# Will this change to a Trainium2 kernel pass its check?

The kernel runs 3 model parts in a row (pe, gru, lumina) on the 8 cores of one Trainium2 chip. It is written with Tile and Bass and kept as a source tree under src/, which a build step joins into one file. The check builds it, runs it in the instruction-level simulator with the race detector on, and compares the outputs with a reference. The source before the change passes.

## The change

~~~diff
--- a/src/gru/output.py
+++ b/src/gru/output.py
@@ -1,5 +1,5 @@
 from src.common.names import P
-from src.gru.config import FIRST_BLOCK, KC, SEQ, UNITS
+from src.gru.config import FIRST_BLOCK, KC, SEQ
 def rows(k, g, first, steps, bank, free, out):
     nc, sb = k.nc, k.sb
     n, x0 = steps * SEQ, SEQ * (FIRST_BLOCK + first)
@@ -9,6 +9,7 @@
     k.pe.after(k.dve, g.compact[first + steps - 1])
     for i in range(8):
         k.stream.wait(k.pe, f"g_w_o{i}")
+    marks = []
     for at, width in ((0, 512), (512, 256)):
         cols = slice(at, at + width)
         for c in range(KC):
@@ -17,6 +18,7 @@
         for c in range(at // P, (at + width) // P):
             nc.tensor.matmul(ps[:, c * P : (c + 1) * P], lhsT=sb.pe_y0[:, c, x0 : x0 + n], rhs=sb.k_ident[:, :], start=False, stop=False)
         inst = nc.tensor.matmul(ps[:, cols], lhsT=sb.k_ones[0:1, 0:n], rhs=sb.g_b_o[:, cols], start=False, stop=True)
-    k.act.after(k.pe, k.pe.mark(inst))
-    return k.act.mark(nc.scalar.copy(out[0:n], ps[:, 0:UNITS]))
+        k.act.after(k.pe, k.pe.mark(inst))
+        marks.append(k.act.mark(nc.scalar.copy(out[0:n, cols], ps[:, cols])))
+    return marks
 
--- a/src/lumina/enter.py
+++ b/src/lumina/enter.py
@@ -12,12 +12,13 @@
     copier.after(k.pe, k.pe.mark(inst))
     copy = k.nc.scalar.copy if copier is k.act else k.nc.vector.tensor_copy
     return copier.mark(copy(out.rearrange("p c t -> p (c t)"), ps))
-def norm_and_send(k, g, rows_mark):
+def norm_and_send(k, g, rows_marks):
     nc, sb = k.nc, k.sb
     y = sb.g_y1[0:32, 1]
-    k.dve.after(k.act, rows_mark)
-    for i in range(2):
-        inst = nc.vector.bn_stats(sb.v_st[0:32, 0, i], y[:, 384 * i : 384 * i + 384])
+    rows_mark = rows_marks[1]
+    for i, cols in enumerate((slice(0, 512), slice(512, 768))):
+        k.dve.after(k.act, rows_marks[i])
+        inst = nc.vector.bn_stats(sb.v_st[0:32, 0, i], y[:, cols])
     k.dve.chain(inst)
     stats = k.dve.mark(nc.vector.bn_aggr(sb.v_mv[0:32, 0], sb.v_st[0:32, 0].rearrange("p a b -> p (a b)")))
     rs = sb.v_rs[0:32, 0:1]
--- a/src/pe/attention.py
+++ b/src/pe/attention.py
@@ -23,7 +23,7 @@
         k.dve.after(*s.max_ring.read[s.max_ring.count - 1])
         mark = k.dve.mark(nc.vector.reduce_max(out=m, in_=sb.pe_m2[:, h, 0:tiles], axis=AXIS.X))
         s.rows[job] = softmax.max_rows(k, m, mark, tiles, s.max_ring, sb.pe_qa[64:65, h, t0 : t0 + n])
-    return [lambda t=t, i=i: unit(t, i) for t in range(tiles) for i in range(2)] + [finish]
+    return [lambda t=t, i=i: unit(t, i) for i in range(2) for t in range(tiles)] + [finish]
 def score(k, s, job, t):
     sb, (j, h) = k.sb, job
     _, _, t0, n, _, _ = CHUNKS[j]
@@ -58,15 +58,23 @@
     if h == 1:
         k.pool.after(k.dve, s.divided[job])
         k.x.scatter(f"mix{j}", sb.pe_mixall[:, :, own : own + each], sb.pe_mix[:, :, own : own + each])
-def run(k, p):
+def begin(k, p):
     s = State()
+    s.maxes = [call for job in JOBS for call in max_units(k, s, job)]
+    k.pe.after(k.dve, p.turns[1, 1].done)
+    k.pe.after(k.pool, p.blank)
+    for which in range(2):
+        k.pe.after(k.act, p.raw[2, which])
+    for _ in range(4):
+        s.maxes.pop(0)()
+    return s
+def run(k, p, s):
     k.pe.after(k.dve, p.values[len(CHUNKS) - 1])
-    k.pe.after(k.pool, p.blank)
     tables.use(k, tables.ATTENTION)
-    maxes = [call for job in JOBS for call in max_units(k, s, job)]
+    maxes = s.maxes
     units = [(job, t) for job in JOBS for t in range(TILES)]
     later = {}
-    for _ in range(9 + LEAD):
+    for _ in range(9 - 4 + LEAD):
         maxes.pop(0)()
     for i in range(len(units) + 2 + LATER[-1]):
         if i < len(units):
--- a/src/pe/first.py
+++ b/src/pe/first.py
@@ -1,5 +1,5 @@
 from src.common import rope, tables
-from src.pe import norm, project
+from src.pe import attention, norm, project
 from src.pe.config import CHUNKS, TILES, by_block
 PRODUCTS = {5: 0, 9: 1, 11: 2}
 ANGLES = {6: 0, 8: 1, 10: 2}
@@ -42,6 +42,8 @@
             project.raw(k, p, i, CHUNKS[i][3], marks[i])
         if t == 8:
             p.blank = blank(k)
+        if t == 12:
+            s = attention.begin(k, p)
     k.norms, p.last, p.angles = n, marks[2][2], angles.copied
-    return p
+    return p, s
 
--- a/src/pe/layer.py
+++ b/src/pe/layer.py
@@ -28,7 +28,7 @@
     loads.x[TILES - 1].done(k.sp)
     for key, out, in_ in (*load.output_weights(k), *load.up_weights(k), *load.down_weights(k)[:4]):
         k.stream.push(key, out, in_)
-    projected = first.run(k, loads)
+    projected, s = first.run(k, loads)
     k.sp.after(k.dve, projected.turns[2, 1].done)
     load.own_rows(k, loads.own)
     for key, out, in_ in load.down_weights(k)[4:]:
@@ -38,7 +38,7 @@
     k.pe.after(k.act, projected.angles)
     k.cols = vectors.turn(k, loads.late, project.BANK_SPARE)
     silu = mod.condition(k, (k.pool, k.cols))
-    s = attention.run(k, projected)
+    attention.run(k, projected, s)
     warm(k, 5, 12)
     mod_loads = lumina_load.mod_weights(k)
     k.x.arrived(k.sp, "mix2")
--- a/src/schedule.py
+++ b/src/schedule.py
@@ -29,8 +29,8 @@
         lumina.heads(k, angles.mark, ones)
         y0.arrived(k, k.sp)
     with passage(k, "middle", plan.MIDDLE_USE, (y1,)):
-        y1.send(k, 64, 32, sb.g_y1[0:32, 1], (k.act, late))
-        first = early()
+        y1.send(k, 64, 32, sb.g_y1[0:32, 1], (k.act, late[1]))
+        first = early()[1]
         y1.send(k, 0, 64, sb.g_y1[0:64, 0], (k.act, first))
         k.pe.after(k.act, first)
         x2 = lumina.middle(k, x)
~~~

## Review

The change splits the GRU output copy into two parts at column 512, feeds bn_stats with uneven slices, and starts score maxima early inside first.run. What do the lines of src/pe/attention.py set for the max units, their banks and their waits?

~~~text
$ cat -n src/pe/attention.py | sed -n '1,80p'
1	from src.common import softmax, tables
2	from src.common.names import AXIS, P
3	from src.pe.config import CHUNKS, SCALE, TILES
4	PIECES = ((0, 640), (640, 640))
5	BANKS_MAX, BANKS_SCORE, BANKS_OUT = (0, 2), (4, 5), (6, 7)
6	JOBS = [(j, h) for j in range(len(CHUNKS)) for h in range(2)]
7	LEAD = 1
8	LATER = (1, 3)
9	class State:
10	    def __init__(self):
11	        self.max_ring, self.score_ring = softmax.Pass(BANKS_MAX), softmax.Pass(BANKS_SCORE)
12	        self.rows, self.scored, self.weighed, self.inverse, self.divided = {}, {}, {}, {}, {}
13	def max_units(k, s, job):
14	    sb, nc = k.sb, k.nc
15	    j, h = job
16	    _, _, t0, n, _, _ = CHUNKS[j]
17	    tiles = n // P
18	    def unit(t, i):
19	        k0, width = PIECES[i]
20	        softmax.max_unit(k, s.max_ring, sb.pe_qa[:, h, t0 + t * P : t0 + (t + 1) * P], sb.pe_ka[:, h], k0, width, sb.pe_m2[:, h, t, i : i + 1])
21	    def finish():
22	        m = sb.pe_m1[:, h, 0:tiles]
23	        k.dve.after(*s.max_ring.read[s.max_ring.count - 1])
24	        mark = k.dve.mark(nc.vector.reduce_max(out=m, in_=sb.pe_m2[:, h, 0:tiles], axis=AXIS.X))
25	        s.rows[job] = softmax.max_rows(k, m, mark, tiles, s.max_ring, sb.pe_qa[64:65, h, t0 : t0 + n])
26	    return [lambda t=t, i=i: unit(t, i) for t in range(tiles) for i in range(2)] + [finish]
27	def score(k, s, job, t):
28	    sb, (j, h) = k.sb, job
29	    _, _, t0, n, _, _ = CHUNKS[j]
30	    probs = (sb.pe_PT0, sb.pe_PT1)[h]
31	    if t == 0:
32	        k.pe.after(k.dve, s.rows[job])
33	    free = (k.pe, s.weighed.get((j - 1, h, t)))
34	    s.scored[job, t] = softmax.score_unit(k, s.score_ring, sb.pe_qa[:, h, t0 : t0 + n], sb.pe_ka[:, h, t * P : (t + 1) * P], n, SCALE, probs[:, t, 0:n], free)
35	def value(k, s, job, t):
36	    sb, (j, h) = k.sb, job
37	    n = CHUNKS[j][3]
38	    probs = (sb.pe_PT0, sb.pe_PT1)[h]
39	    if t == 0:
40	        k.pe.after(k.dve, s.divided.get((j - 1, h)))
41	    s.weighed[j, h, t] = softmax.value_unit(k, sb.bank(BANKS_OUT[h])[:, 0:n], sb.pe_va[:, t, h * P : h * P + P], probs[:, t, 0:n], s.scored[job, t], t == 0, t == TILES - 1)
42	def invert(k, s, job):
43	    sb, (j, h) = k.sb, job
44	    n = CHUNKS[j][3]
45	    mine, sums = softmax.halves(h == 1)
46	    k.act.after(k.pe, s.weighed[j, h, TILES - 1])
47	    k.act.after(k.dve, s.divided.get((j - 1, h)))
48	    k.act.chain(softmax.log(k, sb.pe_ln[mine, 0:n], sb.bank(BANKS_OUT[h])[sums, 0:n]))
49	    s.inverse[job] = k.act.mark(softmax.inverse(k, sb.pe_rl[mine, 0:n], sb.pe_ln[mine, 0:n]))
50	def divide(k, s, job):
51	    sb, (j, h) = k.sb, job
52	    _, _, _, n, each, own = CHUNKS[j]
53	    mine = softmax.halves(h == 1)[0]
54	    src = sb.bank(BANKS_OUT[h])[mine, 0:n].rearrange("p (c w) -> p c w", w=each)
55	    rec = sb.pe_rl[mine, 0:n].rearrange("p (c w) -> p c w", w=each)
56	    k.dve.after(k.act, s.inverse[job])
57	    s.divided[job] = k.dve.mark(k.nc.vector.tensor_mul(sb.pe_mix[mine, :, own : own + each], src, rec))
58	    if h == 1:
59	        k.pool.after(k.dve, s.divided[job])
60	        k.x.scatter(f"mix{j}", sb.pe_mixall[:, :, own : own + each], sb.pe_mix[:, :, own : own + each])
61	def run(k, p):
62	    s = State()
63	    k.pe.after(k.dve, p.values[len(CHUNKS) - 1])
64	    k.pe.after(k.pool, p.blank)
65	    tables.use(k, tables.ATTENTION)
66	    maxes = [call for job in JOBS for call in max_units(k, s, job)]
67	    units = [(job, t) for job in JOBS for t in range(TILES)]
68	    later = {}
69	    for _ in range(9 + LEAD):
70	        maxes.pop(0)()
71	    for i in range(len(units) + 2 + LATER[-1]):
72	        if i < len(units):
73	            score(k, s, *units[i])
74	        if maxes:
75	            maxes.pop(0)()
76	        if 2 <= i < len(units) + 2:
77	            job, t = units[i - 2]
78	            value(k, s, job, t)
79	            if t == TILES - 1:
80	                later[i + LATER[0]] = lambda job=job: invert(k, s, job)
~~~

Lines 4 to 26 show maxima in key pieces 0 to 640 and 640 to 1280, with ring banks 0 and 2; waits were in run at lines 63 and 64. Which projections are live in src/pe/first.py around t == 12?

~~~text
$ cat -n src/pe/first.py | sed -n '1,50p'
1	from src.common import rope, tables
2	from src.pe import norm, project
3	from src.pe.config import CHUNKS, TILES, by_block
4	PRODUCTS = {5: 0, 9: 1, 11: 2}
5	ANGLES = {6: 0, 8: 1, 10: 2}
6	ROTATE = {9: 0, 11: 1, 13: 2}
7	IDLE = {2: 10, 3: 3, 4: 3, 5: 3, 10: 2}
8	def blank(k):
9	    nc, sb = k.nc, k.sb
10	    k.pool.chain(nc.gpsimd.memset(sb.pe_va[:, :, 64:192], 1.0))
11	    k.pool.chain(nc.gpsimd.memset(sb.pe_qa[64:128, :, :], 0.0))
12	    return k.pool.chain(nc.gpsimd.memset(sb.pe_ka[64:128, :, :], 1.0))
13	def run(k, loads):
14	    sb = k.sb
15	    n, p, marks = norm.Norm(), project.Chunks(), {}
16	    angles = rope.Tables(sb.pe_angx, project.BANK_SPARE)
17	    tables.use(k, tables.GATES)
18	    loads.consts.done(k.pe)
19	    for t in range(TILES + 4):
20	        if t < TILES:
21	            norm.stats(k, n, t, loads.x[t])
22	            norm.rows(k, n, t)
23	        if 0 <= t - 1 < TILES:
24	            norm.scale(k, n, t - 1)
25	        if 0 <= t - 2 < TILES:
26	            k.pe.after(k.act, angles.copied)
27	            norm.turn(k, n, t - 2, (0, 1), project.BANK_SPARE, IDLE.get(t, 0))
28	        if t == 4:
29	            scaled, bias = project.fold(k, loads.qkv, loads.early)
30	        i = ANGLES.get(t)
31	        if i is not None:
32	            loads.angles.done(k.pool)
33	            c = CHUNKS[i]
34	            angles.add(k, [(sb.pe_angn[:, a, c[0] : c[0] + c[1]], by_block(out, c)) for a, out in enumerate((sb.pe_cosT, sb.pe_sinT))])
35	        i = ROTATE.get(t)
36	        if i is not None:
37	            project.turn(k, p, i, CHUNKS[i], angles.copied)
38	            project.values(k, p, i, CHUNKS[i], marks[i][2], bias)
39	        i = PRODUCTS.get(t)
40	        if i is not None:
41	            marks[i] = project.products(k, p, i, CHUNKS[i], [(k.act, n.copied[t - 2]), (k.dve, scaled)])
42	            project.raw(k, p, i, CHUNKS[i][3], marks[i])
43	        if t == 8:
44	            p.blank = blank(k)
45	    k.norms, p.last, p.angles = n, marks[2][2], angles.copied
46	    return p
~~~

Lines 4, 6 and 35 to 42 show chunk 2 products and raw at t == 11, the turn of chunk 1 at t == 11 and of chunk 2 at t == 13, so t == 12 lies between. Which banks, tiles and marks does src/pe/project.py use in those calls?

~~~text
$ cat -n src/pe/project.py | sed -n '1,80p'
1	from src.common import rope
2	from src.common.names import ACT, ALU, P
3	from src.pe.config import CHUNKS, KC
4	BANK_Q, BANK_K, BANKS_TURN, BANK_V, BANK_SPARE = 2, 3, (4, 5), 6, 7
5	def fold(k, weights, early):
6	    nc, sb = k.nc, k.sb
7	    weights.done(k.pe)
8	    early.done(k.pe)
9	    ps, pv = sb.bank(BANK_Q), sb.bank(BANK_K)[:, 0:P]
10	    for i in range(2):
11	        for c in range(KC):
12	            nc.tensor.matmul(ps[:, i : i + 1], lhsT=sb.w_qkv[:, i, c], rhs=sb.v_ba[:, c : c + 1], start=(c == 0), stop=False)
13	        inst = nc.tensor.matmul(ps[:, i : i + 1], lhsT=sb.v_bqkv[:, i], rhs=sb.k_ones[0:1, 0:1], start=False, stop=True)
14	    qk = k.pe.mark(inst)
15	    for c in range(KC):
16	        nc.tensor.matmul(pv, lhsT=sb.v_ba[:, c : c + 1].broadcast_to([P, P]), rhs=sb.w_qkv[:, 2, c], start=(c == 0), stop=False)
17	    v = k.pe.mark(nc.tensor.matmul(pv, lhsT=sb.k_ones[0:1, :], rhs=sb.v_bqkv[:, 2], start=False, stop=True))
18	    early.done(k.dve)
19	    gains = k.dve.mark(nc.vector.tensor_copy(sb.v_gaf[:, :], sb.v_ga[:, :]))
20	    k.dve.after(k.pe, qk)
21	    nc.vector.tensor_copy(sb.v_cqk[:, :], ps[:, 0:2])
22	    k.act.after(k.pe, v)
23	    bias = k.act.mark(nc.scalar.copy(sb.pe_cvb[:, :], pv))
24	    k.dve.after(k.pe, v)
25	    k.dve.after(k.dve, gains)
26	    for c in range(KC):
27	        inst = nc.vector.tensor_scalar_mul(sb.w_qkv[:, :, c], sb.w_qkv[:, :, c], sb.v_gaf[:, c : c + 1])
28	    return k.dve.mark(inst), bias
29	class Chunks:
30	    def __init__(self):
31	        self.raw, self.turns, self.values = {}, {}, {}
32	def products(k, s, i, chunk, ready):
33	    nc, sb = k.nc, k.sb
34	    _, _, t0, n, _, _ = chunk
35	    for line, mark in ready:
36	        k.pe.after(line, mark)
37	    marks = []
38	    for which, bank in enumerate((BANK_Q, BANK_K)):
39	        ps = sb.bank(bank)[:, 0:n]
40	        k.pe.after(k.act, s.raw.get((i - 1, which)))
41	        for c in range(KC):
42	            inst = nc.tensor.matmul(ps, lhsT=sb.w_qkv[:, which, c], rhs=sb.pe_hT[:, c, t0 : t0 + n], start=(c == 0), stop=(c == KC - 1))
43	        marks.append(k.pe.mark(inst))
44	    ps = sb.bank(BANK_V)[:, 0:n]
45	    k.pe.after(k.dve, s.values.get(i - 1))
46	    for t in range(n // P):
47	        for c in range(KC):
48	            at = t0 + t * P
49	            inst = nc.tensor.matmul(ps[:, t * P : (t + 1) * P], lhsT=sb.pe_hT[:, c, at : at + P], rhs=sb.w_qkv[:, 2, c], start=(c == 0), stop=(c == KC - 1))
50	    marks.append(k.pe.mark(inst))
51	    return marks
52	def raw(k, s, i, n, marks):
53	    for which, bank in enumerate((BANK_Q, BANK_K)):
54	        k.act.after(k.pe, marks[which])
55	        before = s.turns.get((i - 1, which))
56	        k.act.after(k.dve, before.sin if before else None)
57	        s.raw[i, which] = k.act.mark(
58	            k.nc.scalar.activation(out=k.sb.pe_qb[:, which, 0:n], in_=k.sb.bank(bank)[:, 0:n], func=ACT.Identity, bias=k.sb.v_cqk[:, which : which + 1], scale=1.0)
59	        )
60	def turn(k, s, i, chunk, tables):
61	    sb = k.sb
62	    _, _, t0, n, _, _ = chunk
63	    cols = slice(t0, t0 + n)
64	    k.dve.after(k.act, tables)
65	    for which, dst in enumerate((sb.pe_qa, sb.pe_ka)):
66	        outs = [(slice(0, 64), dst[0:64, 0, cols]), (slice(64, 128), dst[0:64, 1, cols])]
67	        before = s.turns.get((i - 1, which))
68	        s.turns[i, which] = rope.rotate(
69	            k, sb.pe_qb[:, which, 0:n], (k.act, s.raw[i, which]), n, sb.pe_cosT[:, cols], sb.pe_sinT[:, cols], BANKS_TURN[which],
70	            (k.dve, before.sin if before else None), sb.pe_t1[:, which, 0:n], sb.pe_t2[:, which, 0:n], outs,
71	        )
72	def values(k, s, i, chunk, mark, bias):
73	    nc, sb = k.nc, k.sb
74	    _, _, t0, n, _, _ = chunk
75	    ps = sb.bank(BANK_V)[:, 0:n].rearrange("p (t f) -> p t f", f=P)
76	    a, tiles = t0 // P, n // P
77	    k.dve.after(k.pe, mark)
78	    k.dve.after(k.act, bias)
79	    for h, at in ((0, 0), (1, 192)):
80	        add = sb.pe_cvb[:, 64 * h : 64 * h + 64].unsqueeze(1).broadcast_to([P, tiles, 64])
~~~

The same lines leave open the sizes of the chunks and of TILES; which token ranges do CHUNKS in src/pe/config.py give?

~~~text
$ cat -n src/pe/config.py | sed -n '1,60p'
1	from src.common.names import CORES, P
2	TOKENS, WIDTH, HIDDEN = 1280, 1024, 4096
3	KC = WIDTH // P
4	HEAD = 64
5	TILES = TOKENS // P
6	OWN = TOKENS // CORES
7	SLOTS = 16
8	EPS = 1e-5
9	SCALE = 0.125
10	CHUNKS = ((0, 4, 0, 512, 64, 0), (4, 4, 512, 512, 64, 64), (8, 2, 1024, 256, 32, 128))
11	def by_block(ap, chunk):
12	    _, blocks, at, n, _, _ = chunk
13	    return ap[:, at : at + n].rearrange("p (c i b) -> p i c b", c=CORES, i=blocks)
~~~

project.py line 4 names banks 2 to 7, and config.py gives chunks 0 to 512, 512 to 1024, 1024 to 1280; keys 0 to 640 need chunks 0 and 1. Where are max_unit, Pass and the ring functions of softmax defined?

~~~text
$ grep -rnE 'def (max_unit|max_rows|score_unit|rotate|turn|copied|add|rows|after|chain|mark|bank|passage|norm_and_send|warm|use|take)\b|class (Pass|Line|Tables)|output\.rows|norm_and_send|enter\.|early|late\b' src
src/pe/first.py:29:            scaled, bias = project.fold(k, loads.qkv, loads.early)
src/pe/norm.py:16:def rows(k, s, t):
src/pe/norm.py:30:def turn(k, s, t, banks, spare, idle):
src/pe/layer.py:13:        self.early, self.late, self.consts, self.qkv = (Batch(tc, n) for n in ("early", "late", "consts", "qkv"))
src/pe/layer.py:21:    vectors.load_early(k, loads.early)
src/pe/layer.py:23:    vectors.load_late(k, loads.late)
src/pe/layer.py:39:    k.cols = vectors.turn(k, loads.late, project.BANK_SPARE)
src/pe/layer.py:64:    lumina_layer.prefetch_early(k)
src/pe/mlp.py:50:def rows(k, y):
src/pe/project.py:5:def fold(k, weights, early):
src/pe/project.py:8:    early.done(k.pe)
src/pe/project.py:18:    early.done(k.dve)
src/pe/project.py:60:def turn(k, s, i, chunk, tables):
src/gru/output.py:3:def rows(k, g, first, steps, bank, free, out):
src/gru/layer.py:29:    late = output.rows(k, g, 4, 2, 0, [(k.dve, g.mul_n[5])], sb.g_y1[:, 1])
src/gru/layer.py:30:    return g, late, lambda: output.rows(k, g, 0, 4, 3, [], sb.g_y1[:, 0])
src/gru/state.py:14:def turn(k, s, ready):
src/schedule.py:19:        g, late, early = gru.run(k, entry)
src/schedule.py:20:        x = enter.norm_and_send(k, g, late)
src/schedule.py:21:        ones = enter.blank(k)
src/schedule.py:28:        lumina.prefetch_late(k)
src/schedule.py:32:        y1.send(k, 64, 32, sb.g_y1[0:32, 1], (k.act, late))
src/schedule.py:33:        first = early()
src/common/warm.py:1:def warm(k, bank, count):
src/common/arena.py:31:    def bank(self, first, count=1):
src/common/sections.py:5:def passage(k, name, uses, rows=()):
src/common/lines.py:1:class Line:
src/common/lines.py:7:    def mark(self, inst):
src/common/lines.py:11:    def chain(self, inst):
src/common/lines.py:15:    def after(self, line, value):
src/common/tables.py:5:def use(k, name):
src/common/rope.py:2:class Tables:
src/common/rope.py:5:    def add(self, k, jobs):
src/common/rope.py:27:def rotate(k, raw, raw_mark, n, cos, sin, bank, bank_free, t1, t2, outs):
src/common/vectors.py:35:def load_early(k, batch):
src/common/vectors.py:41:def load_late(k, batch):
src/common/vectors.py:49:def turn(k, batch, bank):
src/common/softmax.py:2:class Pass:
src/common/softmax.py:5:    def take(self, k):
src/common/softmax.py:11:def max_unit(k, ring, q, keys, k0, n, out):
(50 lines in all)
~~~

The same reading leaves the ring open: which banks does one max unit write, who reads them, and what frees them in src/common/softmax.py?

~~~text
$ cat -n src/common/softmax.py | sed -n '1,75p'
1	from src.common.names import ACT, AXIS, P
2	class Pass:
3	    def __init__(self, banks):
4	        self.banks, self.count, self.written, self.read = banks, 0, {}, {}
5	    def take(self, k):
6	        u = self.count
7	        self.count += 1
8	        if u >= len(self.banks):
9	            k.pe.after(*self.read[u - len(self.banks)])
10	        return u, self.banks[u % len(self.banks)]
11	def max_unit(k, ring, q, keys, k0, n, out):
12	    nc = k.nc
13	    u, bank = ring.take(k)
14	    ps = k.sb.bank(bank, 2)
15	    for at in range(0, n, 512):
16	        m = min(512, n - at)
17	        inst = nc.tensor.matmul(ps[:, at : at + m], lhsT=q, rhs=keys[:, k0 + at : k0 + at + m], start=True, stop=True)
18	    ring.written[u] = k.pe.mark(inst)
19	    k.dve.after(k.pe, ring.written[u])
20	    ring.read[u] = (k.dve, k.dve.mark(nc.vector.reduce_max(out=out, in_=ps[:, 0:n], axis=AXIS.X)))
21	def max_rows(k, m, mark, count, ring, q_row):
22	    nc = k.nc
23	    u, bank = ring.take(k)
24	    ps = k.sb.bank(bank)[64:65, 0 : count * P]
25	    k.pe.after(k.dve, mark)
26	    for i in range(count):
27	        inst = nc.tensor.matmul(ps[:, i * P : (i + 1) * P], lhsT=m[:, i : i + 1], rhs=k.sb.k_minus[:, :], start=True, stop=True)
28	    ring.written[u] = k.pe.mark(inst)
29	    k.dve.after(k.pe, ring.written[u])
30	    ring.read[u] = (k.dve, k.dve.mark(nc.vector.tensor_copy(q_row, ps)))
31	    return ring.read[u][1]
32	def score_unit(k, ring, q, keys, n, scale, probs, probs_free):
33	    nc = k.nc
34	    u, bank = ring.take(k)
35	    ps = k.sb.bank(bank)[:, 0:n]
36	    ring.written[u] = k.pe.mark(nc.tensor.matmul(ps, lhsT=keys, rhs=q, start=True, stop=True))
37	    k.act.after(k.pe, ring.written[u])
38	    k.act.after(*probs_free)
39	    ring.read[u] = (k.act, k.act.mark(nc.scalar.activation(out=probs, in_=ps, func=ACT.Exp, scale=scale)))
40	    return ring.read[u][1]
41	def value_unit(k, out, values, probs, probs_mark, first, last):
42	    k.pe.after(k.act, probs_mark)
43	    return k.pe.mark(k.nc.tensor.matmul(out, lhsT=values, rhs=probs, start=first, stop=last))
44	def halves(odd):
45	    return (slice(64, 128), slice(0, 64)) if odd else (slice(0, 64), slice(64, 128))
46	def log(k, out, sums):
47	    return k.nc.scalar.activation(out=out, in_=sums, func=ACT.Ln)
48	def inverse(k, out, logs):
49	    return k.nc.scalar.activation(out=out, in_=logs, func=ACT.Exp, scale=-1.0)
~~~

The rotation marks are used by the new wait on turns[1, 1].done; which engine and instruction do sin and done stand for in src/common/rope.py?

~~~text
$ cat -n src/common/rope.py | sed -n '1,70p'
1	from src.common.names import ALU, P
2	class Tables:
3	    def __init__(self, wide, bank):
4	        self.wide, self.bank, self.turned, self.copied = wide, bank, 0, 0
5	    def add(self, k, jobs):
6	        nc, sb = k.nc, k.sb
7	        k.pool.after(k.pe, self.turned)
8	        for i, (angles, _) in enumerate(jobs):
9	            n = angles.shape[1]
10	            for h in range(2):
11	                src = angles.unsqueeze(3).broadcast_to([P, n, 32, 2])
12	                spread = k.pool.mark(nc.gpsimd.tensor_copy(self.wide[:, 4 * i : 4 * i + n, h], src))
13	        k.pe.after(k.pool, spread)
14	        k.pe.after(k.act, self.copied)
15	        ps = sb.bank_bf(self.bank)
16	        for i, (angles, _) in enumerate(jobs):
17	            for t in range(angles.shape[1]):
18	                src = self.wide[:, 4 * i + t].rearrange("p h i two -> p (h i two)")
19	                inst = nc.tensor.transpose(ps[:, (4 * i + t) * P : (4 * i + t + 1) * P], src, sb.k_ident[:, :])
20	        self.turned = k.pe.mark(inst)
21	        k.act.after(k.pe, self.turned)
22	        for i, (angles, out) in enumerate(jobs):
23	            cols = ps[:, 4 * i * P : (4 * i + angles.shape[1]) * P]
24	            self.copied = k.act.mark(nc.scalar.copy(out, cols.rearrange("p (t c b) -> p t c b", c=8, b=16)))
25	class Turn:
26	    turned = sin = done = None
27	def rotate(k, raw, raw_mark, n, cos, sin, bank, bank_free, t1, t2, outs):
28	    nc, sb, r = k.nc, k.sb, Turn()
29	    ps = sb.bank(bank)[:, 0:n]
30	    k.pe.after(*raw_mark)
31	    k.pe.after(*bank_free)
32	    r.turned = k.pe.mark(nc.tensor.matmul(ps, lhsT=sb.k_turn[:, :], rhs=raw, start=True, stop=True))
33	    k.dve.after(*raw_mark)
34	    nc.vector.tensor_mul(t1, raw, cos)
35	    k.dve.after(k.pe, r.turned)
36	    r.sin = k.dve.chain(nc.vector.tensor_mul(t2, ps, sin))
37	    for rows, dst in outs:
38	        inst = nc.vector.tensor_tensor(out=dst, in0=t1[rows], in1=t2[rows], op=ALU.add)
39	    r.done = k.dve.mark(inst)
40	    return r
~~~

softmax.py lines 5 to 20, with attention.py lines 5 and 20, show the first two ring units write banks 0-1 and 2-3 with no ring wait, and reduce_max lands in pe_m2; rope.py line 39 makes done a DVE mark. Hazards so far: banks 0-3 against norm.turn and raw, pe_m2 and pe_qa memory against tiles still live at t == 12, keys 0 to 640, g_y1 halves. Where is pe_m2 placed, and who touches it?

~~~text
$ grep -rnE 'pe_m2|pe_m1|v_st\b|g_y1' src
src/pe/norm.py:12:    nc.vector.bn_stats(sb.v_st[:, slot, 0], x[:, 0:512])
src/pe/norm.py:13:    m = k.dve.mark(nc.vector.bn_stats(sb.v_st[:, slot, 1], x[:, 512:1024]))
src/pe/norm.py:15:    s.stats[t] = k.dve.mark(nc.vector.bn_aggr(sb.v_mv[:, slot], sb.v_st[:, slot].rearrange("p a b -> p (a b)")))
src/pe/plan.py:29:    ("pe_m2", A0 + 20480, (P, 2, 4, 2), F32, "att", "att"),
src/pe/plan.py:30:    ("pe_m1", A0 + 20608, (P, 2, 4), BF, "att", "att"),
src/pe/attention.py:20:        softmax.max_unit(k, s.max_ring, sb.pe_qa[:, h, t0 + t * P : t0 + (t + 1) * P], sb.pe_ka[:, h], k0, width, sb.pe_m2[:, h, t, i : i + 1])
src/pe/attention.py:22:        m = sb.pe_m1[:, h, 0:tiles]
src/pe/attention.py:24:        mark = k.dve.mark(nc.vector.reduce_max(out=m, in_=sb.pe_m2[:, h, 0:tiles], axis=AXIS.X))
src/gru/layer.py:29:    late = output.rows(k, g, 4, 2, 0, [(k.dve, g.mul_n[5])], sb.g_y1[:, 1])
src/gru/layer.py:30:    return g, late, lambda: output.rows(k, g, 0, 4, 3, [], sb.g_y1[:, 0])
src/gru/plan.py:22:    ("g_y1", A0 + 30464, (P, 2, 768), BF, "gru", "l_wo"),
src/schedule.py:32:        y1.send(k, 64, 32, sb.g_y1[0:32, 1], (k.act, late))
src/schedule.py:34:        y1.send(k, 0, 64, sb.g_y1[0:64, 0], (k.act, first))
src/common/vectors.py:24:    ("v_st", 1600, (P, 3, 2, 6), F32, "start", "end"),
src/lumina/plan.py:62:    "k_mats", "k_eps", "pe_y0", "g_w_o", "g_hC", "g_b_o", "g_y1", "l_mod", "l_g2", "l_recv", "l_x2", "l_xT", "l_x2b", "l_c", "l_sq2", "l_rstd",
src/lumina/enter.py:17:    y = sb.g_y1[0:32, 1]
src/lumina/enter.py:20:        inst = nc.vector.bn_stats(sb.v_st[0:32, 0, i], y[:, 384 * i : 384 * i + 384])
src/lumina/enter.py:22:    stats = k.dve.mark(nc.vector.bn_aggr(sb.v_mv[0:32, 0], sb.v_st[0:32, 0].rearrange("p a b -> p (a b)")))
~~~

The softmax lines do not show who used banks 0 and 1 before. Which engine copies out of banks 0 and 1 in norm.turn of src/pe/norm.py, and which mark is n.copied?

~~~text
$ cat -n src/pe/norm.py | sed -n '1,65p'
1	from src.common import consts
2	from src.common.warm import warm
3	from src.common.names import ALU, P
4	from src.pe.config import CHUNKS, EPS, KC
5	class Norm:
6	    def __init__(self):
7	        self.stats, self.roots, self.rows, self.turned, self.copied = {}, {}, {}, {}, {}
8	def stats(k, s, t, x_batch):
9	    nc, sb, slot = k.nc, k.sb, t % 3
10	    x = sb.pe_x[:, t]
11	    x_batch.done(k.dve)
12	    nc.vector.bn_stats(sb.v_st[:, slot, 0], x[:, 0:512])
13	    m = k.dve.mark(nc.vector.bn_stats(sb.v_st[:, slot, 1], x[:, 512:1024]))
14	    k.dve.after(k.dve, m)
15	    s.stats[t] = k.dve.mark(nc.vector.bn_aggr(sb.v_mv[:, slot], sb.v_st[:, slot].rearrange("p a b -> p (a b)")))
16	def rows(k, s, t):
17	    nc, sb, slot = k.nc, k.sb, t % 3
18	    rs = sb.v_rs[:, slot : slot + 1]
19	    k.pool.after(k.dve, s.stats[t])
20	    k.pool.chain(nc.gpsimd.tensor_scalar_add(rs, sb.v_mv[:, slot, 1:2], EPS))
21	    s.roots[t] = k.pool.mark(consts.inverse_root(k, rs, 1))
22	def scale(k, s, t):
23	    nc, sb, slot = k.nc, k.sb, t % 3
24	    k.dve.after(k.pool, s.roots[t])
25	    k.dve.after(k.dve, s.stats[t])
26	    k.dve.after(k.pe, s.turned.get(t - 4))
27	    s.rows[t] = k.dve.mark(
28	        nc.vector.tensor_scalar(out=sb.pe_hn[:, t % 4], in0=sb.pe_x[:, t], scalar1=sb.v_mv[:, slot, 0:1], scalar2=sb.v_rs[:, slot : slot + 1], op0=ALU.subtract, op1=ALU.mult)
29	    )
30	def turn(k, s, t, banks, spare, idle):
31	    nc, sb, bank = k.nc, k.sb, banks[t % 2]
32	    ps = sb.bank_bf(bank).rearrange("p (k t) -> p k t", k=KC)
33	    warm(k, spare, idle)
34	    k.pe.after(k.dve, s.rows[t])
35	    k.pe.after(k.act, s.copied.get(t - 2))
36	    for c in range(KC):
37	        inst = nc.tensor.transpose(ps[:, c], sb.pe_hn[:, t % 4, c:1024:KC], sb.k_ident[:, :])
38	    s.turned[t] = k.pe.mark(inst)
39	    first, blocks, at, n, _, _ = CHUNKS[min(t // 4, 2)]
40	    dst = sb.pe_hT[:, :, at : at + n].rearrange("p k (c i b) -> p k i c b", c=8, i=blocks)[:, :, t - first]
41	    k.act.after(k.pe, s.turned[t])
42	    s.copied[t] = k.act.mark(nc.scalar.copy(dst, ps.rearrange("p k (c b) -> p k c b", b=16)))
~~~

The new waits rest on the marks of the lines; how do mark, chain and after count and wait in src/common/lines.py?

~~~text
$ cat -n src/common/lines.py | sed -n '1,50p'
1	class Line:
2	    def __init__(self, tc, engine, name):
3	        self.e, self.name = engine, name
4	        self.sem = tc.alloc_semaphore(f"line_{name}")
5	        self.n = 0
6	        self.seen = {}
7	    def mark(self, inst):
8	        inst.then_inc(self.sem, 1)
9	        self.n += 1
10	        return self.n
11	    def chain(self, inst):
12	        value = self.mark(inst)
13	        self.after(self, value)
14	        return value
15	    def after(self, line, value):
16	        if value and self.seen.get(line.name, 0) < value:
17	            self.e.wait_ge(line.sem, value)
18	            self.seen[line.name] = value
19	class Batch:
20	    def __init__(self, tc, name):
21	        self.name, self.sem, self.n = name, tc.alloc_semaphore(f"batch_{name}"), 0
22	    def load(self, engine, out, in_):
23	        engine.dma_start(out=out, in_=in_).then_inc(self.sem, 16)
24	        self.n += 16
25	        return self
26	    def done(self, line):
27	        if line.seen.get(self.name, 0) < self.n:
28	            line.e.wait_ge(self.sem, self.n)
29	            line.seen[self.name] = self.n
~~~

The GRU half of the change is still unread on its old side; which banks and columns does src/gru/output.py fill and copy before the change?

~~~text
$ cat -n src/gru/output.py | sed -n '1,30p'
1	from src.common.names import P
2	from src.gru.config import FIRST_BLOCK, KC, SEQ, UNITS
3	def rows(k, g, first, steps, bank, free, out):
4	    nc, sb = k.nc, k.sb
5	    n, x0 = steps * SEQ, SEQ * (FIRST_BLOCK + first)
6	    ps = sb.bank(bank, 2)[0:n]
7	    for line, mark in free:
8	        k.pe.after(line, mark)
9	    k.pe.after(k.dve, g.compact[first + steps - 1])
10	    for i in range(8):
11	        k.stream.wait(k.pe, f"g_w_o{i}")
12	    for at, width in ((0, 512), (512, 256)):
13	        cols = slice(at, at + width)
14	        for c in range(KC):
15	            lhs = sb.g_hC[:, c, first : first + steps].rearrange("p s b -> p (s b)")
16	            nc.tensor.matmul(ps[:, cols], lhsT=lhs, rhs=sb.g_w_o[:, c, cols], start=(c == 0), stop=False)
17	        for c in range(at // P, (at + width) // P):
18	            nc.tensor.matmul(ps[:, c * P : (c + 1) * P], lhsT=sb.pe_y0[:, c, x0 : x0 + n], rhs=sb.k_ident[:, :], start=False, stop=False)
19	        inst = nc.tensor.matmul(ps[:, cols], lhsT=sb.k_ones[0:1, 0:n], rhs=sb.g_b_o[:, cols], start=False, stop=True)
20	    k.act.after(k.pe, k.pe.mark(inst))
21	    return k.act.mark(nc.scalar.copy(out[0:n], ps[:, 0:UNITS]))
~~~

Lines.py makes each line a monotone counter whose wait covers earlier marks; norm.py line 42 and first.py line 41 show PE waits for copied[9]. pe_m2 sits at A0 + 20480 with label att. Which tiles in src/pe/plan.py share those bytes, and when do they end?

~~~text
$ cat -n src/pe/plan.py | sed -n '1,80p'
1	from src.common.names import BF, F32, P
2	W_QKV, W_O, W_UP, W_DN, A0 = 4096, 10240, 26624, 92160, 157696
3	X_TILES = W_DN + 45056
4	DN_HEAD = 16
5	ROWS = (
6	    ("w_qkv", W_QKV, (P, 3, 8, P), BF, "start", "qkv"),
7	    ("w_o", W_O, (P, 8, 1024), BF, "start", "wo"),
8	    ("w_up", W_UP, (P, 8, 8, 512), BF, "start", "up"),
9	    ("w_dn", W_DN, (P, DN_HEAD, 1024), BF, "start", "down"),
10	    ("w_dn_tail", W_DN + DN_HEAD * 2048, (P, 32 - DN_HEAD, 1024), BF, "att", "down"),
11	    ("pe_x", X_TILES, (P, 10, 1024), BF, "start", "qkv"),
12	    ("pe_hT", A0, (P, 8, 1280), BF, "start", "qkv"),
13	    ("pe_hn", W_DN + 32768, (P, 4, 1024), BF, "start", "qkv"),
14	    ("pe_qb", A0 + 24576, (P, 2, 512), BF, "start", "qkv"),
15	    ("pe_t1", A0 + 26624, (P, 2, 512), BF, "start", "qkv"),
16	    ("pe_t2", W_DN + 40960, (P, 2, 512), BF, "start", "qkv"),
17	    ("pe_cvb", A0 + 28672, (P, P), F32, "start", "qkv"),
18	    ("pe_qa", A0 + 29184, (P, 2, 1280), BF, "start", "att"),
19	    ("pe_ka", A0 + 34304, (P, 2, 1280), BF, "start", "att"),
20	    ("pe_va", A0 + 39424, (P, 10, 256), BF, "start", "att"),
21	    ("pe_cosT", A0 + 44544, (P, 1280), BF, "start", "qkv"),
22	    ("pe_sinT", A0 + 47104, (P, 1280), BF, "start", "qkv"),
23	    ("pe_mixall", A0 + 49664, (P, 8, 160), BF, "start", "wo"),
24	    ("v_bqkv", A0 + 53504, (1, 3, P), BF, "start", "qkv"),
25	    ("pe_angn", A0 + 52224, (P, 2, 10, 32), BF, "start", "qkv"),
26	    ("pe_angx", W_DN + 43008, (P, 8, 2, 32, 2), BF, "start", "qkv"),
27	    ("pe_PT0", A0, (P, 10, 512), BF, "att", "att"),
28	    ("pe_PT1", A0 + 10240, (P, 10, 512), BF, "att", "att"),
29	    ("pe_m2", A0 + 20480, (P, 2, 4, 2), F32, "att", "att"),
30	    ("pe_m1", A0 + 20608, (P, 2, 4), BF, "att", "att"),
31	    ("pe_ln", A0 + 20672, (P, 512), F32, "att", "att"),
32	    ("pe_rl", A0 + 22720, (P, 512), F32, "att", "att"),
33	    ("pe_mix", A0 + 24768, (P, 8, 160), BF, "att", "wo"),
34	    ("pe_xo", A0 + 44544, (P, 2, 1024), BF, "att", "att"),
35	    ("pe_xT", A0 + 52224, (P, 8, 160), BF, "att", "wo"),
36	    ("pe_x2", A0, (P, 8, 160), F32, "wo", "down"),
37	    ("pe_x2b", A0 + 5120, (P, 8, 160), BF, "wo", "wo"),
38	    ("pe_c", A0 + 7680, (P, 8, 160), F32, "wo", "wo"),
39	    ("pe_sq", A0 + 12800, (P, 8, 160), BF, "wo", "wo"),
40	    ("pe_h2", A0 + 15360, (P, 8, 160), BF, "wo", "up"),
41	    ("pe_rstd", A0 + 17920, (P, 2, 160), F32, "wo", "wo"),
42	    ("pe_hid", A0 + 29184, (P, 32, 160), BF, "up", "down"),
43	    ("pe_y0", A0 + 19200, (P, 8, 160), BF, "down", "l_wo"),
44	    ("pe_y0n", A0 + 21760, (P, 2, 1024), BF, "down", "gru_out"),
45	)
~~~

plan.py rows 12 and 14 leave A0 + 20480 to A0 + 24576 between pe_hT (20480 bytes from 8 * 1280 * 2) and pe_qb, so pe_m2 meets no earlier tile of that plan. enter.py line 22 aggregates two bn_stats records, which the change makes 512 and 256 wide instead of 384 and 384. No PSUM, SBUF or wait hazard is left open on the lines read; the weighting of uneven records stays open. Does the changed kernel pass the check?

## Verdict

1. The change moves four maxima (tiles 0 to 3, keys 0 to 640, head 0) to t == 12 of first.run, and splits the GRU output copy and bn_stats at column 512.
2. Keys and queries: run waited for values[2]. Now turns[1, 1].done, a DVE mark, covers chunks 0 and 1 (tokens 0 to 1024), and blank covers rows 64 to 127. Chunk 2 is written later, at columns 1024 to 1280. Later maxima still follow values[2].
3. Banks: the ring takes 0-1 and 2-3 unguarded at first. Products at t == 11 put copied[9] before PE (first.py 41, norm.py 42); raw[2, 0] and raw[2, 1] free banks 2 and 3. At t == 13 banks 4 and 5 are written; vectors.turn uses 7.
4. pe_m2 starts at A0 + 20480, where pe_hT ends (8 * 1280 * 2 bytes); pe_qb starts at A0 + 24576. In that plan pe_y0 shares its bytes, but only from "down" on, after att; no earlier tile does.
5. Waits at t == 12 point to marks issued earlier, so no cycle appears. Pops stay 4 + 6 = 10.
6. The two output parts meet at a bank boundary (column 512, 512 floats). Each copy follows its PE mark, each bn_stats its copy mark; later readers use marks[1], which covers both.
7. Heaviest risk: records of 512 and 256 values in bn_aggr. Their weighting is still open; count weighting is likely. The width 512 is already used in norm.py.

Forecast: passes.

## The check

~~~text
tile_stack_pe_gru_lumina.py: 44 modules, 1743 lines
Relative error of output 0 in the simulator: 2.944e-03
Relative error of output 1 in the simulator: 3.911e-03
Relative error of output 2 in the simulator: 4.374e-03
1 passed
~~~

## What the pass rests on

The result printed 1 passed and three relative errors, the largest 4.374e-03. Products at t == 11 already wait for values[1], a DVE mark after turns[1, 1].done, and PE waits at t == 10 for a Pool mark issued after blank; raw[2] has no such second cover on the lines read. Does the run fail once PE no longer waits for raw[2]?

In attention.begin the two waits of PE for raw[2, 0] and raw[2, 1] keep the second max unit, which writes banks 2 and 3, behind the ACT activations that copy chunk 2 out of those banks into pe_qb. Other waits of PE before t == 12 reach only ACT marks older than raw[2, 0], among them copied[9]. Without the loop the matmuls of the unit have no order against the ACT reads, so the race detector should report RaceCondition on PSUM.

~~~diff
--- a/src/pe/attention.py
+++ b/src/pe/attention.py
@@ -63,8 +63,6 @@
     s.maxes = [call for job in JOBS for call in max_units(k, s, job)]
     k.pe.after(k.dve, p.turns[1, 1].done)
     k.pe.after(k.pool, p.blank)
-    for which in range(2):
-        k.pe.after(k.act, p.raw[2, which])
     for _ in range(4):
         s.maxes.pop(0)()
     return s
~~~

Likely a bank conflict: PsumBankConflict between a PE matmul of max_unit writing bank 2 and the ACT activation of project.raw reading chunk 2 from it.

~~~text
tile_stack_pe_gru_lumina.py: 44 modules, 1741 lines
E   concourse.bass_interp.WorkerRaceCondition: Worker process crashed during simulation: 1 (exit code 1), 2 (exit code 1), 3 (exit code 1), 4 (exit code 1), 5 (exit code 1), 6 (exit code 1), 7 (exit code 1), 8 (exit code 1)
E   Worker 1 raised bass_rust.PsumBankConflict: PSUM bank conflict (core 0): PE WRITE(psum_banks) and the earlier Activation READ(psum_banks) both use PSUM bank 2, partitions 0-31, and nothing orders them: the earlier instruction is Activation instruction #32 and engine PE is only synchronized with Activation instructions through #31. Two engines may not access one 2048-byte PSUM bank within the same 32-partition quadrant at the same time, reads included and whether or not their bytes overlap (here partitions 0-127 on Activation and 0-127 on PE): the bank is one single-ported RAM per partition and the hardware does not arbitrate. On trn2 the NEFF runs to completion and NRT reports TRAINIUM_NC_ERROR_TYPE_PSUM_COLLISION (NRT_EXEC_COMPLETED_WITH_ERR, code 1004), a colliding read can return corrupted data and a colliding Activation or DVE write is mostly dropped; measured for every pairing of a PE write, an Activation read or write and a DVE read or write in one block, clean across quadrants and across banks. Order the two with a semaphore wait, or put them on different banks. (neuron-cc
E   Prior Instruction I-822 : ACT Activation wait:S[line_dve]>=38 out=[dt.bfloat16@timed_kernel/pe_qb_124_set:[[1024, 128], [1, 256]]] in=[dt.float32@psum_banks_set+1024:[[4096, 128], [1, 256]], dt.float32@timed_kernel/v_cqk_112_set:[[2, 128], [1, 1]], 1, 0] func=ActivationFunctionType.Identity  update:S[line_act]++1 layer=timed_kernel
E   Current Instruction I-830 :  PE Matmult out=[dt.float32@psum_banks_set+1024:[[4096, 128], [1, 512]]] in=[dt.bfloat16@timed_kernel/pe_ka_129_set:[[2560, 128], [1, 512]], dt.bfloat16@timed_kernel/pe_qa_128_set+128:[[2560, 128], [1, 128]]] start_tensor_calc=True stop_tensor_calc=True tile_size=(128, 128) tile_position=(0, 0)  layer=timed_kernel
E   Prior READ AP: PhysicalAccessPattern(ap=[[4096, 128], [1, 256]], offset=1024, dtype=dt.float32, dynamic_ap_info=None, memref='psum_banks', memsetref='psum_banks_set', shape_register=None, bass_ap=None)
E   Current WRITE AP: PhysicalAccessPattern(ap=[[4096, 128], [1, 512]], offset=1024, dtype=dt.float32, dynamic_ap_info=None, memref='psum_banks', memsetref='psum_banks_set', shape_register=None, bass_ap=None)
E   Prior Instruction Traceback:
E     File "test_sim_stack_pe_gru_lumina.py", line 1161, in test_tile_stack_pe_gru_lumina
E       _rtest()
E     File "test_sim_stack_pe_gru_lumina.py", line 867, in test_tile_stack_pe_gru_lumina
E       _ret = tile_stack_pe_gru_lumina_kernel(tc, ins, outs)
E     File "src/main.py:35, in tile_stack_pe_gru_lumina_kernel
E       schedule__run(k)
E     File "src/schedule.py:12, in schedule__run
E       schedule__stages(k)
E     File "src/schedule.py:17, in schedule__stages
E       y, entry = pe_layer__run(k)
E     File "src/pe/layer.py:31, in pe_layer__run
E       projected, s = pe_first__run(k, loads)
E     File "src/pe/first.py:42, in pe_first__run
E       pe_project__raw(k, p, i, pe_config__CHUNKS[i][3], marks[i])
E     File "src/pe/project.py:58, in pe_project__raw
E       k.nc.scalar.activation(out=k.sb.pe_qb[:, which, 0:n], in_=k.sb.bank(bank)[:, 0:n], func=common_names__ACT.Identity, bias=k.sb.v_cqk[:, which : which + 1], scale=1.0)
E   Current Instruction Traceback:
E     File "test_sim_stack_pe_gru_lumina.py", line 1161, in test_tile_stack_pe_gru_lumina
E       _rtest()
E     File "test_sim_stack_pe_gru_lumina.py", line 867, in test_tile_stack_pe_gru_lumina
E       _ret = tile_stack_pe_gru_lumina_kernel(tc, ins, outs)
E     File "src/main.py:35, in tile_stack_pe_gru_lumina_kernel
E       schedule__run(k)
E     File "src/schedule.py:12, in schedule__run
E       schedule__stages(k)
E     File "src/schedule.py:17, in schedule__stages
E       y, entry = pe_layer__run(k)
E     File "src/pe/layer.py:31, in pe_layer__run
E       projected, s = pe_first__run(k, loads)
E     File "src/pe/first.py:46, in pe_first__run
E       s = pe_attention__begin(k, p)
E     File "src/pe/attention.py:67, in pe_attention__begin
E       s.maxes.pop(0)()
...
E       common_softmax__max_unit(k, s.max_ring, sb.pe_qa[:, h, t0 + t * common_names__P : t0 + (t + 1) * common_names__P], sb.pe_ka[:, h], k0, width, sb.pe_m2[:, h, t, i : i + 1])
E     File "src/common/softmax.py:17, in common_softmax__max_unit
E       inst = nc.tensor.matmul(ps[:, at : at + m], lhsT=q, rhs=keys[:, k0 + at : k0 + at + m], start=True, stop=True)
E   (The other workers' errors are in this exception's `raised`, and on stderr.)
1 failed
~~~

## Why

In src/pe/attention.py, begin has PE wait for ACT's marks raw[2, 0] and raw[2, 1] before the early maxima. The second ring unit of softmax.max_unit writes from bank 2, out of which project.raw has ACT copy chunk 2 into pe_qb. With both waits removed, worker 1 raised PsumBankConflict: PE was synchronized with Activation only through #31, while the read of bank 2 was #32. That run does not isolate raw[2, 1] and bank 3, the other new waits, or the uneven bn_stats records.

To carry away: the maxima held where PE waited for raw[2, 0] before their first write to bank 2, in rope.rotate before the change and in begin after it, and failed where nothing ordered the two.

Read before the verdict: src/pe/attention.py:1-80, src/pe/first.py:1-50, src/pe/project.py:1-80, src/pe/config.py:1-60, src/common/softmax.py:1-75, src/common/rope.py:1-70, src/pe/norm.py:1-65, src/common/lines.py:1-50, src/gru/output.py:1-30, src/pe/plan.py:1-80.
